# Will this change to a Trainium2 kernel pass its check?

The kernel runs 3 model parts in a row (granite350, mixerl, yuan) on the 8 cores of one Trainium2 chip. It is written with Tile and Bass and kept as a source tree under src/, which a build step joins into one file. The check builds it, runs it in the instruction-level simulator with the race detector on, and compares the outputs with a reference. The source before the change passes.

## The change

~~~diff
--- a/src/common/exchange.py
+++ b/src/common/exchange.py
@@ -3,10 +3,10 @@
 from src.common.types import ALL, I32
 class Exchange:
     def __init__(self, tc, stack, buffers, count):
-        self.tc, self.k = tc, 0
+        self.tc, self.k, self.coming = tc, 0, {}
         self.cc = stack.enter_context(tc.collective(replica_groups=ALL, shared_outs=[b[:] for b in buffers], sems=count))
     def send(self, out, src, **pattern):
-        sem = self._next()
+        sem = self.coming[out.tensor.name] = self._next()
         inc = self.cc.remote_dma_broadcast_einops(out, src, remote_sem=sem, **pattern)
         self.cc.wait_inc(sem, inc, acquire=[out])
     def gather_rows(self, out, src):
@@ -15,13 +15,14 @@
         self.send(out, src, repeat="R p f -> S p R f")
     def scatter(self, out, src):
         self.send(out[:], _flat(src[:], 1), rearrange="R p (S f) -> S p R f")
-    def pair(self, out, src):
-        sem = self._next()
-        out, src = (_flat(t, 1) for t in (out, src))
+    def pair(self, *transfers):
+        transfers = [(self._next(), *(_flat(t, 1) for t in each)) for each in transfers]
         for arm in self.tc.SwitchCoreId([mybir.EngineType.Pool], n=128):
             peer = get_cc_xor_peer_info(arm.logical % 128, 1)
-            self.cc.remote_dma(out.bitcast(I32), src.bitcast(I32), remote_sem=sem, pid=peer.peer_pid, routing_id=peer.peer_routing_id, dma_engine_mask=peer.peer_dma_mask)
-        self.cc.wait_inc(sem, bin(peer.peer_dma_mask).count("1"), acquire=[out])
+            for sem, out, src in transfers:
+                self.cc.remote_dma(out.bitcast(I32), src.bitcast(I32), remote_sem=sem, pid=peer.peer_pid, routing_id=peer.peer_routing_id, dma_engine_mask=peer.peer_dma_mask)
+        for sem, out, src in transfers:
+            self.cc.wait_inc(sem, bin(peer.peer_dma_mask).count("1"), acquire=[out])
     def gather(self, out, src):
         sem = self._next()
         for arm in self.tc.SwitchCoreId([mybir.EngineType.Pool], n=128):
--- a/src/common/warm.py
+++ b/src/common/warm.py
@@ -9,4 +9,11 @@
 def waiting(k, bank, count):
     with k.beats.section(f"warm{k.beats.k}") as S:
         beat(S, k.nc, k, bank, count)
+def coming(k, bank, out, count):
+    sem = k.ex.coming[out.name].sem
+    with k.beats.section(f"warm{k.beats.k}") as S:
+        for n in (3, 5, 7):
+            k.nc.tensor.wait_ge(sem, 2 * n)
+            keep(S, k.nc, k, bank, count)
+        beat(S, k.nc, k, bank, 1)
 
--- a/src/granite350/mlp.py
+++ b/src/granite350/mlp.py
@@ -65,17 +65,16 @@
     S.act.mark(nc.scalar.activation(m.part[other, half], bank[other, :], ACT.Copy, scale=C.RESIDUAL))
     S.dve.wait(S.pe, mark)
     S.dve.mark(nc.vector.scalar_tensor_tensor(m.x1[own, half], bank[own, :], C.RESIDUAL, m.x1[own, half], op0=ALU.mult, op1=ALU.add))
-def early(S, nc, k, fills):
+def early(S, nc, k, came):
     m, ar = k.g, k.arena
     ready = [S.dve.mark(nc.vector.tensor_copy(m.xT[0][:, 4 * h : 4 * h + 4, 64:128], m.xr[0][:, 4 * h : 4 * h + 4, :])) for h in range(2)]
-    fills[0]()
+    came()
     factors(S, nc, k)
     S.act.mark(nc.scalar.copy(m.xT[1][:, :, 0:64], m.xr[1][:]))
     S.leave(S.act, m.xT[1], m.xr[1])
     marks = products(S, nc, k, EARLY, "w_gate", ready)
     S.act.wait(S.dve, k.factors_ready)
     gated = gate(S, nc, k, EARLY, marks)
-    fills[1]()
     hid = up(S, nc, k, EARLY, products(S, nc, k, EARLY, "w_up"), gated)
     ready = [flip(S, nc, k, EARLY, n, hid[n], line, copy) for n, (line, copy) in enumerate(((S.act, nc.scalar.copy), (S.dve, nc.vector.tensor_copy)))]
     for n in range(2):
--- a/src/granite350/order.py
+++ b/src/granite350/order.py
@@ -24,17 +24,18 @@
     with k.beats.section("granite_own") as S:
         attention.run(S, nc, k)
         mixout.run(S, nc, k)
-    for out, src in ((g.xr[0], g.xs[0]), (g.xr[1], g.xs[1]), (g.fr, g.fo)):
-        ex.pair(out[:], src[:])
+    ex.pair((g.xr[0][:], g.xs[0][:]))
+    ex.pair((g.xr[1][:], g.xs[1][:]), (g.fr[:], g.fo[:]))
     k.stream.batch("y_in3", sent=(*g.xs, g.fo))
-    def first():
+    def came():
         mixer_fold.scale(S, nc, k)
         S.pool.wait(S.dve, S.dve.n)
         blank(S, nc, k.y.y0)
     with k.beats.section("granite_early") as S:
-        mlp.early(S, nc, k, (first, lambda: fold.scale(S, nc, k, 0)))
-    ex.pair(g.got[mlp.rows(mlp.EARLY, True), :], g.part[mlp.rows(mlp.EARLY, False), :])
+        mlp.early(S, nc, k, came)
+    ex.pair((g.got[mlp.rows(mlp.EARLY, True), :], g.part[mlp.rows(mlp.EARLY, False), :]))
     with k.beats.section("granite_late_gate") as S:
+        fold.scale(S, nc, k, 0)
         mlp.late_gate(S, nc, k)
     fold.section(k, 0, 1, scaled=True)
 
--- a/src/mixerl/order.py
+++ b/src/mixerl/order.py
@@ -29,8 +29,8 @@
         yuan_hidden.pad_weights(S, nc, k)
         for i in (6, 7):
             yuan_fold.diagonals(S, nc, k, i)
-    ex.pair(g.got[mlp.rows(mlp.LATE, True), :], g.part[mlp.rows(mlp.LATE, False), :])
-    warm.waiting(k, 5, 12)
+    ex.pair((g.got[mlp.rows(mlp.LATE, True), :], g.part[mlp.rows(mlp.LATE, False), :]))
+    warm.coming(k, 5, m.x2full, 6)
     k.stream.batch("y_in6", sent=(m.x2b,))
     with section("mixer_channels") as S:
         channels.first(S, nc, k)
~~~

## Review

Nothing has been read yet beyond the change itself, which alters pair, send, a new warm wait, and the order of the granite early section. How does the present exchange code allocate semaphores and wait for arrivals?

~~~text
$ cat -n src/common/exchange.py | sed -n '1,60p'
1	from concourse import mybir
2	from concourse.replica_groups import get_cc_xor_peer_info
3	from src.common.types import ALL, I32
4	class Exchange:
5	    def __init__(self, tc, stack, buffers, count):
6	        self.tc, self.k = tc, 0
7	        self.cc = stack.enter_context(tc.collective(replica_groups=ALL, shared_outs=[b[:] for b in buffers], sems=count))
8	    def send(self, out, src, **pattern):
9	        sem = self._next()
10	        inc = self.cc.remote_dma_broadcast_einops(out, src, remote_sem=sem, **pattern)
11	        self.cc.wait_inc(sem, inc, acquire=[out])
12	    def gather_rows(self, out, src):
13	        src = src[:].bitcast(I32)
14	        out, src = (_flat(t, n) for t, n in ((out[:].bitcast(I32), 2), (src, 1)))
15	        self.send(out, src, repeat="R p f -> S p R f")
16	    def scatter(self, out, src):
17	        self.send(out[:], _flat(src[:], 1), rearrange="R p (S f) -> S p R f")
18	    def pair(self, out, src):
19	        sem = self._next()
20	        out, src = (_flat(t, 1) for t in (out, src))
21	        for arm in self.tc.SwitchCoreId([mybir.EngineType.Pool], n=128):
22	            peer = get_cc_xor_peer_info(arm.logical % 128, 1)
23	            self.cc.remote_dma(out.bitcast(I32), src.bitcast(I32), remote_sem=sem, pid=peer.peer_pid, routing_id=peer.peer_routing_id, dma_engine_mask=peer.peer_dma_mask)
24	        self.cc.wait_inc(sem, bin(peer.peer_dma_mask).count("1"), acquire=[out])
25	    def gather(self, out, src):
26	        sem = self._next()
27	        for arm in self.tc.SwitchCoreId([mybir.EngineType.Pool], n=128):
28	            core = arm.logical % 128
29	            rank = core % 8
30	            if rank:
31	                peer = get_cc_xor_peer_info(core, rank)
32	                self.cc.remote_dma(out[:, rank - 1, :], src, remote_sem=sem, pid=peer.peer_pid, routing_id=peer.peer_routing_id, dma_engine_mask=peer.peer_dma_mask)
33	            else:
34	                masks = [get_cc_xor_peer_info(core + r, r).peer_dma_mask for r in range(1, 8)]
35	                self.cc.wait_inc(sem, sum(bin(m).count("1") for m in masks), acquire=[out])
36	    def _next(self):
37	        self.k += 1
38	        return self.cc.sems[self.k - 1]
39	def _flat(ap, dims):
40	    names = "abcd"[: len(ap.shape) - 1]
41	    kept, merged = names[: dims - 1], names[dims - 1 :]
42	    return ap.rearrange(f"p {' '.join(names)} -> p {' '.join(kept)} ({' '.join(merged)})") if len(merged) > 1 else ap
~~~

Lines 36 to 38 of src/common/exchange.py give each transfer the next entry of cc.sems, and lines 18 to 24 put one transfer and one wait in each pair. What stands around the changed wait in src/mixerl/order.py?

~~~text
$ cat -n src/mixerl/order.py | sed -n '1,75p'
1	from src.common import warm
2	from src.granite350 import mlp
3	from src.granite350.config import EARLY
4	from src.mixerl import channels, hand, output, tokens
5	from src.mixerl import config as C
6	from src.yuan import fold as yuan_fold
7	from src.yuan import hidden as yuan_hidden
8	def run(k):
9	    nc, g, m, ex, section = k.nc, k.g, k.m, k.ex, k.beats.section
10	    own = dict(rearrange="R (j i) (S f) -> S (i R) j f", sizes={"i": 16})
11	    with section("mixer_hand") as S:
12	        mlp.output(S, nc, k, mlp.EARLY)
13	        hand.run(S, nc, k)
14	    ex.send(m.ht[:], m.hn[0:EARLY, :], **own)
15	    ex.send(m.xt[:], g.y0[0:EARLY, :], **own)
16	    with section("granite_late_up") as S:
17	        mlp.late_up(S, nc, k)
18	        S.pool.mark(nc.gpsimd.tensor_copy(k.consts.ident32[:], k.consts.ident[:]))
19	        S.leave(S.pool, k.consts.ident, k.consts.ident32)
20	    k.stream.batch("m_down", sent=(m.hn, g.y0))
21	    with section("mixer_tokens") as S:
22	        tokens.run(S, nc, k)
23	    ex.gather_rows(m.x2full, m.x2b)
24	    yuan_fold.section(k, 1, 2)
25	    with section("granite_late_down") as S:
26	        mlp.late_down(S, nc, k)
27	    yuan_fold.section(k, 2, 3)
28	    with section("yuan_pad") as S:
29	        yuan_hidden.pad_weights(S, nc, k)
30	        for i in (6, 7):
31	            yuan_fold.diagonals(S, nc, k, i)
32	    ex.pair(g.got[mlp.rows(mlp.LATE, True), :], g.part[mlp.rows(mlp.LATE, False), :])
33	    warm.waiting(k, 5, 12)
34	    k.stream.batch("y_in6", sent=(m.x2b,))
35	    with section("mixer_channels") as S:
36	        channels.first(S, nc, k)
37	    for j in C.FIRST:
38	        ex.scatter(m.got[j], m.part[j])
39	    k.stream.batch("y_in7", sent=m.part[0:2])
40	    with section("mixer_last") as S:
41	        scaled = yuan_fold.scale(S, nc, k, 4)
42	        channels.last(S, nc, k)
43	        mlp.output(S, nc, k, mlp.LATE)
44	        S.dve.wait(S.act, scaled)
45	        yuan_fold.add(S, nc, k, 4)
46	    with section("mixer_output") as S:
47	        output.first(S, nc, k)
48	    ex.gather_rows(m.y1[0], m.y1o[0])
49	    k.stream.batch("y_down2", sent=m.y1o[0:1])
50	    with section("mixer_down2") as S:
51	        channels.down(S, nc, k, 2)
52	    ex.scatter(m.got[2], m.part[2])
53	    with section("yuan_fold5") as S:
54	        yuan_fold.run(S, nc, k, (5,))
55	        yuan_fold.on_pe(S, nc, k, 6, (0, 1, 2), S.act, nc.scalar.copy)
56	        yuan_fold.on_pe(S, nc, k, 7, (3, 6, 7), S.dve, nc.vector.tensor_copy)
~~~

Lines 36 to 38 of src/common/exchange.py give each transfer its own entry of cc.sems, in the order of issue. What does src/common/warm.py do at present, and on which engine and bank?

~~~text
$ cat -n src/common/warm.py | sed -n '1,30p'
1	def keep(S, nc, k, bank, count):
2	    for _ in range(count):
3	        nc.tensor.matmul(k.arena.bank(bank)[:, 0:256], lhsT=k.consts.ident[:], rhs=k.consts.zeros[:], start=True, stop=True)
4	def beat(S, nc, k, bank, count):
5	    keep(S, nc, k, bank, count)
6	    c = k.consts
7	    S.pe.mark(nc.tensor.matmul(k.arena.bank(bank)[:, 0:128], lhsT=c.ident[:], rhs=c.ident[:], start=True, stop=True))
8	    S.leave(S.pe, c.ident, c.zeros, k.arena.pairs[bank // 2])
9	def waiting(k, bank, count):
10	    with k.beats.section(f"warm{k.beats.k}") as S:
11	        beat(S, k.nc, k, bank, count)
~~~

Lines 1 to 11 of src/common/warm.py put the warm matmuls on nc.tensor, and line 33 of src/mixerl/order.py issues them with bank 5. Hazards so far: the new wait reads a semaphore that wait_inc also handles, fold.scale changes its place, and xr[1] and fr share a switch. In which Tile file is the collective's wait_inc with an acquire argument defined?

~~~text
$ grep -rnE 'def wait_inc|def collective\(|class TileCollective|class CollectiveSem|class .*Collective|def inc_expected|class MonotonicSemaphore' lib/concourse
(library or docs, not printed)
~~~

The list gave no view of how src uses semaphores directly. Where in src do raw waits, semaphore clears and raw increments appear, so that the new wait_ge of nc.tensor can be placed beside them?

~~~text
$ grep -rnE 'wait_ge|sem_clear|\.sem\b|then_inc|coming|warm\.|tensor\.name|out\.name|x2full' src
src/common/section.py:3:        self.eng, self.sem, self.n, self.met = eng, sem, 0, {}
src/common/section.py:5:        inst.then_inc(self.sem, 1)
src/common/section.py:13:            self.eng.wait_ge(line.sem, n)
src/common/section.py:27:                self.done.setdefault((line.sem, line.n), [])
src/common/section.py:31:            self.done.setdefault((line.sem, line.n), []).extend(t[:] for t in tensors)
src/common/stream.py:20:                        eng.dma_start(out=out, in_=src).then_inc(sem, 16)
src/setup.py:43:    buffers = [g.kall, g.vall, *g.xr, g.fr, g.got, m.xt, m.ht, m.x2full, *m.got, *m.y1, *y.got, y.y0, *y.y2]
src/granite350/front.py:31:    warm.beat(S, nc, k, 5, 18)
src/granite350/front.py:54:    warm.keep(S, nc, k, 5, 8)
src/granite350/front.py:58:    warm.keep(S, nc, k, 5, 22)
src/granite350/mixout.py:41:            warm.keep(S, nc, k, 0, 5)
src/granite350/mixout.py:44:            warm.keep(S, nc, k, 0, 16)
src/granite350/attention.py:8:    warm.keep(S, nc, k, 6, 6)
src/granite350/attention.py:12:        warm.keep(S, nc, k, 6, zeros)
src/mixerl/order.py:23:    ex.gather_rows(m.x2full, m.x2b)
src/mixerl/order.py:33:    warm.waiting(k, 5, 12)
src/mixerl/plan.py:24:        x2full=recv(9728, "x2full", [128, 8, 420]),
src/mixerl/channels.py:10:        last = nc.vector.bn_aggr(m.small[:, 16 * j : 16 * j + 2], m.x2full[:, :, 384 + 12 * j : 396 + 12 * j].bitcast(F32))
src/mixerl/channels.py:13:    warm.keep(S, nc, k, 5, 12)
src/mixerl/channels.py:19:    src = m.x2full[:, :, 128 * j : 128 * j + 128]
src/mixerl/channels.py:74:    S.leave(S.dve, m.x2full, m.hT, m.small, *ar.pairs[0:2], *m.hj)
~~~

src/mixerl/channels.py lines 10 and 74 show that x2full is read by nc.vector.bn_aggr and left by S.dve, away from the new PE wait. Lines 603 and 727 of lib/concourse/tile.py are the context class and its wait. Does the wait leave, subtract or clear the count that the new PE wait reads?

~~~text
$ cat -n lib/concourse/tile.py | sed -n '683,762p'
(library or docs, not printed)
~~~

Lines 727 to 762 of lib/concourse/tile.py describe arrivals as counts on a slot: on a slot that is not a kept one, and without block_collective, the wait marker runs nothing itself, and later accesses to the buffers in acquire wait for the arrivals; no subtraction is described. src/common/section.py lines 3 to 31 hold the marks and waits of a section. What orders one section against the next, and in what way does Tile see the instructions and semaphores of a section that holds the new wait?

~~~text
$ cat -n src/common/section.py | sed -n '1,70p'
1	class Line:
2	    def __init__(self, eng, sem):
3	        self.eng, self.sem, self.n, self.met = eng, sem, 0, {}
4	    def mark(self, inst):
5	        inst.then_inc(self.sem, 1)
6	        self.n += 1
7	        return self.n
8	    def settle(self, inst):
9	        self.wait(self, self.mark(inst))
10	        return self.n
11	    def wait(self, line, n):
12	        if n > self.met.get(line, 0):
13	            self.eng.wait_ge(line.sem, n)
14	            self.met[line] = n
15	class Section:
16	    def __init__(self, tc, sems, name):
17	        self.tc, self.name, self.done = tc, name, {}
18	        nc = tc.nc
19	        self.pe, self.act, self.dve, self.pool = (Line(e, s) for e, s in zip((nc.tensor, nc.scalar, nc.vector, nc.gpsimd), sems))
20	    def __enter__(self):
21	        self.body = self.tc.tile_critical(name=self.name, done=self.done)
22	        self.body.__enter__()
23	        return self
24	    def __exit__(self, *exc):
25	        for line in (self.pe, self.act, self.dve, self.pool):
26	            if line.n:
27	                self.done.setdefault((line.sem, line.n), [])
28	        return self.body.__exit__(*exc)
29	    def leave(self, line, *tensors):
30	        if line.n:
31	            self.done.setdefault((line.sem, line.n), []).extend(t[:] for t in tensors)
32	class Beats:
33	    def __init__(self, tc):
34	        self.tc, self.k = tc, 0
35	        self.sets = [[tc.alloc_semaphore(f"{e}{i}") for e in ("pe", "act", "dve", "pool")] for i in range(2)]
36	    def section(self, name):
37	        self.k += 1
38	        return Section(self.tc, self.sets[self.k % 2], name)
~~~

src/common/section.py lines 3 to 38 wrap each section in tile_critical with two alternating sets of semaphores. The new waits at 6, 10 and 14 look like partial counts, and may be met by increments of different cores. What does lib/concourse/race_detector.pyi name for races, waits and increments?

~~~text
$ grep -rnE 'class |race|wait|inc' lib/concourse/race_detector.pyi
(library or docs, not printed)
~~~

lib/concourse/race_detector.pyi names SemaphoreRace at line 42 but its lines listed here do not state its rule. src/granite350/order.py line 39 calls fold.section with scaled=True, so scale runs earlier, and the change moves fold.scale(0) into granite_late_gate. What do scale, add and section in src/yuan/fold.py read, write and mark?

~~~text
$ cat -n src/yuan/fold.py | sed -n '1,70p'
1	from src.common.types import ACT, ALU
2	def run(S, nc, k, blocks):
3	    for i in blocks:
4	        S.dve.wait(S.act, scale(S, nc, k, i))
5	        add(S, nc, k, i)
6	def _halves(k, i):
7	    w = k.stream.tiles[f"y_in{i}"]
8	    return w, *(w[:, a : a + 2, :].rearrange("p a n -> p (a n)") for a in (0, 2))
9	def scale(S, nc, k, i):
10	    w, _, second = _halves(k, i)
11	    done = S.act.mark(nc.scalar.activation(second, second, ACT.Copy, scale=k.g_y[:, 8 + i : 9 + i]))
12	    S.leave(S.act, w, k.consts.cols)
13	    return done
14	def add(S, nc, k, i):
15	    w, first, second = _halves(k, i)
16	    S.dve.mark(nc.vector.scalar_tensor_tensor(first, first, k.g_y[:, i : i + 1], second, op0=ALU.mult, op1=ALU.add))
17	    S.leave(S.dve, w, k.consts.cols)
18	def diagonals(S, nc, k, i):
19	    ident = k.consts.ident
20	    for h in range(2):
21	        S.pool.settle(nc.gpsimd.tensor_scalar(k.y.diag[i % 2][:, h, :], ident[:], k.g_y[:, 8 * h + i : 8 * h + i + 1], None, op0=ALU.mult))
22	    S.leave(S.pool, k.y.diag[i % 2], ident, k.consts.cols)
23	def on_pe(S, nc, k, i, banks, line, copy):
24	    w, first, second = _halves(k, i)
25	    diag = k.y.diag[i % 2]
26	    marks = []
27	    for n, bank in enumerate(banks):
28	        cols = slice(512 * n, min(512 * n + 512, 1376))
29	        out = k.arena.bank(bank)[:, 0 : cols.stop - cols.start]
30	        for h, half in enumerate((first, second)):
31	            last = nc.tensor.matmul(out, lhsT=diag[:, h, :], rhs=half[:, cols], start=h == 0, stop=h == 1)
32	        marks.append((out, cols, S.pe.mark(last)))
33	    for out, cols, mark in marks:
34	        line.wait(S.pe, mark)
35	        line.mark(copy(first[:, cols], out))
36	    pairs = [k.arena.pairs[p] for p in sorted({b // 2 for b in banks})]
37	    S.leave(S.pe, w, diag, *pairs)
38	    S.leave(line, w, *pairs)
39	def section(k, a, b, scaled=False):
40	    with k.beats.section(f"yuan_fold{a}") as S:
41	        for i in range(a, b):
42	            add(S, k.nc, k, i) if scaled else run(S, k.nc, k, (i,))
~~~

src/yuan/fold.py lines 9 to 13 list w under act. How does src/setup.py size the slots and fix the instruction order?

~~~text
$ cat -n src/setup.py | sed -n '1,75p'
1	from types import SimpleNamespace
2	from src.common.arena import CONST, RECV, Arena, Region
3	from src.common.consts import Consts
4	from src.common.exchange import Exchange
5	from src.common.section import Beats
6	from src.common.stream import Stream
7	from src.common.types import BF
8	from src.granite350 import config as granite_config
9	from src.granite350 import plan as granite_plan
10	from src.mixerl import plan as mixer_plan
11	from src.yuan import plan as yuan_plan
12	def build(tc, ins, stack):
13	    nc = tc.nc
14	    k = SimpleNamespace(nc=nc)
15	    k.arena = ar = Arena(nc, stack)
16	    k.w = {n.removeprefix("granite350_"): v for n, v in ins.items() if n.startswith("granite350_")}
17	    mw = {n.removeprefix("mixerl_"): v for n, v in ins.items() if n.startswith("mixerl_")}
18	    yw = {n.removeprefix("yuan_"): v for n, v in ins.items() if n.startswith("yuan_")}
19	    k.g, k.m, k.y = granite_plan.tensors(ar), mixer_plan.tensors(ar), yuan_plan.tensors(ar)
20	    region = Region(ar, CONST, RECV)
21	    k.consts = c = Consts(region, granite_config.BIG)
22	    k.cos, k.sin = region("cos", [128, 32], BF, 2), region("sin", [128, 32], BF, 2)
23	    k.g_t, k.b_t, k.b_dn = (region(n, [128, 128], BF, 2) for n in ("g_t", "b_t", "b_dn"))
24	    k.b_c16 = region("b_c16", [128, 8], BF, 2)
25	    k.rows = {"g_t": (k.g_t, mw["g_t0"]), "b_t": (k.b_t, mw["b_t0"]), "b_dn": (k.b_dn, mw["b_c0down"])}
26	    k.g_a, k.g_m = (c.gain(k.w[n], granite_plan.ORDER) for n in ("g_a", "g_m"))
27	    k.g_c, k.b_c = (c.gain(mw[n], "(p k) -> p k") for n in ("g_c0", "b_c0"))
28	    k.b_tu, k.b_td, k.b_up, k.g_y = (c.turned(v) for v in (mw["b_tu0"], mw["b_td0"], mw["b_c0up"], yw["g_m"]))
29	    k.ss1, k.r1, k.ss2, k.r2 = (k.g.small[:, i : i + 1] for i in range(4))
30	    k.stream = Stream(ar, tc)
31	    granite_plan.loads(k.stream, k.w)
32	    mixer_plan.loads(k.stream, mw, "m_up")
33	    granite_plan.loads_down(k.stream, k.w)
34	    yuan_plan.loads_in(k.stream, yw, range(0, 2))
35	    mixer_plan.loads(k.stream, mw, "m_tok")
36	    yuan_plan.loads_in(k.stream, yw, range(2, 4))
37	    mixer_plan.loads(k.stream, mw, "m_down")
38	    yuan_plan.loads_in(k.stream, yw, range(4, 8))
39	    yuan_plan.loads_down(k.stream, yw)
40	    k.beats = Beats(tc)
41	    k.sems = {n: tc.alloc_semaphore(f"in_{n}") for n in ("x", "cos", "sin", "gains", "late", "rows", *k.rows)}
42	    g, m, y = k.g, k.m, k.y
43	    buffers = [g.kall, g.vall, *g.xr, g.fr, g.got, m.xt, m.ht, m.x2full, *m.got, *m.y1, *y.got, y.y0, *y.y2]
44	    stack.enter_context(tc.manual_schedule())
45	    k.ex = Exchange(tc, stack, buffers, 26)
46	    return k
~~~

src/setup.py lines 44 and 45 keep traced order through manual_schedule and take 26 slots. The lines of src/granite350/mlp.py which hold late_gate and the end of early were not read. Do any of those lines depend on the mark that the moved fold.scale makes on act?

~~~text
$ cat -n src/granite350/mlp.py | sed -n '80,135p'
80	    ready = [flip(S, nc, k, EARLY, n, hid[n], line, copy) for n, (line, copy) in enumerate(((S.act, nc.scalar.copy), (S.dve, nc.vector.tensor_copy)))]
81	    for n in range(2):
82	        evacuate(S, nc, k, EARLY, n, down(S, nc, k, EARLY, n, ready))
83	    S.leave(S.pe, m.hidT, *m.hid, k.consts.ident, *[k.stream.tiles[f"w_down{h}"] for h in range(2)], *ar.pairs)
84	    S.leave(S.dve, m.xT[0], m.xr[0], m.x1, m.hidT, *m.hid, *m.sg, m.small, *ar.pairs)
85	    S.leave(S.act, m.part, m.hidT, m.small, *ar.pairs)
86	def late_gate(S, nc, k):
87	    gate(S, nc, k, LATE, products(S, nc, k, LATE, "w_gate"))
88	def late_up(S, nc, k):
89	    m, ar = k.g, k.arena
90	    hid = up(S, nc, k, LATE, products(S, nc, k, LATE, "w_up"), (0, 0))
91	    for n in range(2):
92	        flip(S, nc, k, LATE, n, hid[n], S.act, nc.scalar.copy)
93	    S.leave(S.pe, *m.hid, k.consts.ident, ar.pairs[2])
94	    S.leave(S.dve, *m.hid, *m.sg, m.small, ar.pairs[1])
95	    S.leave(S.act, m.hidT, ar.pairs[2])
96	def late_down(S, nc, k):
97	    m, ar = k.g, k.arena
98	    for n in range(2):
99	        evacuate(S, nc, k, LATE, n, down(S, nc, k, LATE, n))
100	    S.leave(S.pe, m.hidT, *[k.stream.tiles[f"w_down{h}"] for h in range(2)], ar.pairs[3])
101	    S.leave(S.act, m.part, ar.pairs[3])
102	    S.leave(S.dve, m.x1, ar.pairs[3])
103	def output(S, nc, k, e):
104	    m, own = k.g, rows(e, True)
105	    k.y0_ready = []
106	    for n, (line, eng) in enumerate(((S.dve, nc.vector), ((S.pool, nc.gpsimd), (S.dve, nc.vector))[e])):
107	        half = slice(512 * n, 512 * n + 512)
108	        k.y0_ready.append((line, line.settle(eng.tensor_tensor(m.y0[own, half], m.got[own, half], m.x1[own, half], op=ALU.add))))
109	        S.leave(line, m.y0, m.got, m.x1)
~~~

mlp.py lines 80 to 109 use no act mark of the moved scale. The rule of SemaphoreRace stays open. What do the stub comments of race_detector.pyi say of how increments are credited to a wait?

~~~text
$ cat -n lib/concourse/race_detector.pyi | sed -n '112,190p'
(library or docs, not printed)
~~~

The lines of race_detector.pyi name update_semaphore and on_remote_dma_received but do not state the rule for a partial count. The size of the broadcast's increment also stays open. Does the run report the PE wait on the x2full slot, or does the changed kernel get through?

## Verdict

1. The change lets PE wait on the x2full slot at 6, 10 and 14, each wait followed by warm matmuls, joins two pair sends in one switch, and moves fold.scale(0) to granite_late_gate.
2. fold.scale: src/yuan/fold.py line 12 leaves w under act, so Tile orders the later add (line 42) in its own section. src/granite350/mlp.py lines 80 to 87 use no mark of it. Closed.
3. Pair: src/common/exchange.py lines 36 to 38 still give each transfer its own slot, and each wait acquires its own tile. The sends of xr[1] and fr now share one switch, and both sources stand in the calls after granite_own.
4. Deadlock: setup.py line 44 keeps traced order, and src/mixerl/order.py sends x2full at line 23, before the warm section at line 33. A hang would need an increment below 14; its size was not read. Open, weighed as unlikely.
5. Bank 5: warm.py lines 3 to 8 leave its pair under PE, and mlp.py lines 93 and 95 leave pairs[2] under PE and act, so Tile orders the matmuls after those uses.
6. Weightiest: before, wait_inc made readers wait for the full count. Now PE waits for part of a count that several cores' sends raise, with nothing ordering them; any mix of arrivals can meet 6 or 10. The detector's exact rule was not found, so this is open, but SemaphoreRace likely fires there.

Forecast: semaphore race.

## The check

~~~text
tile_stack_granite350_mixerl_yuan.py: 42 modules, 1473 lines
E   concourse.bass_interp.WorkerRaceCondition: Worker process crashed during simulation: 2 (exit code 1), 3 (exit code 1), 6 (exit code 1), 7 (exit code 1), 8 (exit code 1)
E   Worker 2 raised bass_rust.SemaphoreRace: PE (I-9330) waits for semaphore $142 collective_8_88 >= 6, which can be met by core 6 (I-1869) (incremented it to 2), core 1 (I-1869) (incremented it to 4), core 3 (I-1869) (incremented it to 6) and also by core 7 (I-1869) (incremented it to 8), core 4 (I-1869) (incremented it to 10), core 5 (I-1869) (incremented it to 12): on hardware the wait may pass after either.
E   (The other workers' errors are in this exception's `raised`, and on stderr.)
1 failed
~~~

## Finding the cause

The run raised SemaphoreRace on PE at the wait for 6, with increments of 2 from six named cores, so the open question is settled and the kernel fails. Which values and instructions do the other workers report in check.log, and does the count show an end at 14 or 16?

~~~text
$ grep -rnE 'SemaphoreRace|RaceCondition|incremented it to' check.log
29:bass_rust.SemaphoreRace: PE (I-9330) waits for semaphore $142 collective_8_88 >= 6, which can be met by core 6 (I-1869) (incremented it to 2), core 3 (I-1869) (incremented it to 4), core 7 (I-1869) (incremented it to 6) and also by core 1 (I-1869) (incremented it to 8), core 4 (I-1869) (incremented it to 10), core 5
43:bass_rust.SemaphoreRace: PE (I-9330) waits for semaphore $142 collective_8_88 >= 6, which can be met by core 6 (I-1869) (incremented it to 2), core 1 (I-1869) (incremented it to 4), core 3 (I-1869) (incremented it to 6) and also by core 7 (I-1869) (incremented it to 8), core 4 (I-1869) (incremented it to 10), core 5
59:bass_rust.SemaphoreRace: core 7 (I-1869) increments semaphore 142:collective_8_88 from 6 to 8 and is ordered neither after PE (I-9330)'s wait for it >= 6 nor after core 6 (I-1869) (incremented it to 2), core 3 (I-1869) (incremented it to 4), core 5 (I-1869) (incremented it to 6), which that wait counted: on hardware
73:bass_rust.SemaphoreRace: PE (I-9330) waits for semaphore $142 collective_8_88 >= 6, which can be met by core 6 (I-1869) (incremented it to 2), core 3 (I-1869) (incremented it to 4), core 7 (I-1869) (incremented it to 6) and also by core 4 (I-1869) (incremented it to 10), core 5 (I-1869) (incremented it to 12), core 
87:bass_rust.SemaphoreRace: PE (I-9330) waits for semaphore $142 collective_8_88 >= 6, which can be met by core 6 (I-1869) (incremented it to 2), core 7 (I-1869) (incremented it to 4), core 3 (I-1869) (incremented it to 6) and also by core 4 (I-1869) (incremented it to 10), core 5 (I-1869) (incremented it to 12), core 
101:E   concourse.bass_interp.WorkerRaceCondition: Worker process crashed during simulation: 2 (exit code 1), 3 (exit code 1), 6 (exit code 1), 7 (exit code 1), 8 (exit code 1)
102:E   Worker 2 raised bass_rust.SemaphoreRace: PE (I-9330) waits for semaphore $142 collective_8_88 >= 6, which can be met by core 6 (I-1869) (incremented it to 2), core 1 (I-1869) (incremented it to 4), core 3 (I-1869) (incremented it to 6) and also by core 7 (I-1869) (incremented it to 8), core 4 (I-1869) (incremen
~~~

The run raised SemaphoreRace at the partial wait for 6. A wait for the full count needs the value that the broadcast verb of the collective returns. Where does lib/concourse/tile.py define that verb and its return type?

~~~text
$ grep -rnE 'remote_dma_broadcast_einops|remote_sem_inc\(|-> int:' lib/concourse/tile.py
(library or docs, not printed)
~~~

The worker message names PE at the value 6 and increments of 2 per core. What do the first PE instructions of src/mixerl/channels.py do after the warm section, and do they need x2full in full anyway?

~~~text
$ cat -n src/mixerl/channels.py | sed -n '1,45p'
1	from src.common import norms, transpose, warm
2	from src.common.matmul import accumulate
3	from src.common.types import ACT, BF, F32
4	from src.mixerl import config as C
5	from src.yuan import fold as yuan_fold
6	NORM_BANKS = (6, 7, 0)
7	def factors(S, nc, k):
8	    m, c = k.m, k.consts
9	    for j in range(C.TILES):
10	        last = nc.vector.bn_aggr(m.small[:, 16 * j : 16 * j + 2], m.x2full[:, :, 384 + 12 * j : 396 + 12 * j].bitcast(F32))
11	    came = S.dve.mark(last)
12	    S.pe.wait(S.dve, came)
13	    warm.keep(S, nc, k, 5, 12)
14	    S.pool.wait(S.dve, came)
15	    var = m.small[:, 0 : 16 * C.TILES].rearrange("p (j s) -> p j s", s=16)[:, :, 1]
16	    S.dve.wait(S.pool, norms.rsqrt(S, nc, var, var, 1.0, C.EPS, c.half[:].broadcast_to((128, C.TILES))))
17	def apply(S, nc, k, j):
18	    m = k.m
19	    src = m.x2full[:, :, 128 * j : 128 * j + 128]
20	    return S.dve.mark(norms.apply(nc, m.hj[j][:].rearrange("p (c f) -> p c f", c=8), src, m.small[:, 16 * j : 16 * j + 2]))
21	def turn(S, nc, k, j, normed):
22	    m, c = k.m, k.consts
23	    S.pe.wait(S.dve, normed)
24	    out = k.arena.bank(NORM_BANKS[j]).bitcast(BF)
25	    cols = m.hj[j][:].rearrange("p (q i) -> p i q", i=8)
26	    t = transpose.blocks(S, nc, c.ident, [out[:, 128 * i : 128 * i + 128] for i in range(8)], [cols[:, i, :] for i in range(8)])
27	    line, copy = ((S.act, nc.scalar.copy), (S.dve, nc.vector.tensor_copy))[j > 0]
28	    line.wait(S.pe, t)
29	    k.hT_ready[j] = (line, line.mark(copy(m.hT[:, :, 128 * j : 128 * j + 128], out.rearrange("p (i t) -> p i t", i=8))))
30	def up(S, nc, k, group):
31	    m, ar = k.m, k.arena
32	    w = k.stream.tiles["m_up"]
33	    for j in group:
34	        S.pe.wait(*k.hT_ready[j])
35	    cols = slice(128 * group[0], 128 * group[-1] + 128)
36	    k.gelu_done = []
37	    for n in range(4):
38	        out = ar.bank(n)[:, 0 : 128 * len(group)]
39	        t = accumulate(S, nc, out, [(w[:, i, 128 * n : 128 * n + 128], m.hT[:, i, cols]) for i in range(8)])
40	        S.act.wait(S.pe, t)
41	        k.gelu_done.append(S.act.mark(nc.scalar.activation(m.gc[:, n, cols], out, ACT.Gelu_apprx_tanh, bias=m.b_up[:, n : n + 1])))
42	def down(S, nc, k, j):
43	    m, ar = k.m, k.arena
44	    w = k.stream.tiles["m_down"]
45	    for mark in k.gelu_done:
~~~

Line 1009 of lib/concourse/tile.py returns the increment of a broadcast as an int; check.log names the wait for 6 and, at line 59, an increment from 6 to 8 that is not ordered with it. channels.py lines 10 to 13 read x2full on DVE before PE goes on. Does a PE wait for the full count, with matmuls on both sides, pass the check?

The message names PE at the wait for semaphore collective_8_88 >= 6, in the loop that the change adds to src/common/warm.py as coming. That semaphore is the slot of gather_rows for m.x2full, which src/mixerl/order.py sends before the warm section. Each sending core raises it by 2 in one broadcast, and no order stands between the cores: worker 2 saw cores 6, 1 and 3 make the 6, while cores 7, 4 and 5 could have made it too. check.log line 59 shows the other face, core 7 raising 6 to 8 unordered with that wait. The steps 10 and 14 in the loop are likewise fixed counts of unordered increments. Before the change, PE read no count of this slot here, and wait_inc announced the full increment that send receives.

~~~diff
--- a/src/common/exchange.py
+++ b/src/common/exchange.py
@@ -6,9 +6,10 @@
         self.tc, self.k, self.coming = tc, 0, {}
         self.cc = stack.enter_context(tc.collective(replica_groups=ALL, shared_outs=[b[:] for b in buffers], sems=count))
     def send(self, out, src, **pattern):
-        sem = self.coming[out.tensor.name] = self._next()
+        sem = self._next()
         inc = self.cc.remote_dma_broadcast_einops(out, src, remote_sem=sem, **pattern)
         self.cc.wait_inc(sem, inc, acquire=[out])
+        self.coming[out.tensor.name] = sem.sem, inc
     def gather_rows(self, out, src):
         src = src[:].bitcast(I32)
         out, src = (_flat(t, n) for t, n in ((out[:].bitcast(I32), 2), (src, 1)))
--- a/src/common/warm.py
+++ b/src/common/warm.py
@@ -10,10 +10,9 @@
     with k.beats.section(f"warm{k.beats.k}") as S:
         beat(S, k.nc, k, bank, count)
 def coming(k, bank, out, count):
-    sem = k.ex.coming[out.name].sem
+    sem, inc = k.ex.coming[out.name]
     with k.beats.section(f"warm{k.beats.k}") as S:
-        for n in (3, 5, 7):
-            k.nc.tensor.wait_ge(sem, 2 * n)
-            keep(S, k.nc, k, bank, count)
-        beat(S, k.nc, k, bank, 1)
+        keep(S, k.nc, k, bank, 2 * count)
+        k.nc.tensor.wait_ge(sem, inc)
+        beat(S, k.nc, k, bank, count)
 
~~~

The kernel likely passes: the PE wait takes the same full count that send announces, so every increment of the slot is needed to meet it and none can come after it. Twelve warm matmuls run before the wait, and the rest run once the rows have arrived.

~~~text
tile_stack_granite350_mixerl_yuan.py: 42 modules, 1473 lines
Relative error of output 0 in the simulator: 1.542e-03
Relative error of output 1 in the simulator: 3.785e-03
Relative error of output 2 in the simulator: 4.882e-03
1 passed
~~~

The fix was run again with one part left out at a time (lines of the changed kernel):
- src/common/exchange.py:9: not needed, the check passes without it.
- src/common/exchange.py:12: needed; without it: E   TypeError: cannot unpack non-iterable bass_rust.CollectiveSemaphoreHandle object
- src/common/warm.py:13: needed; without it: E   AttributeError: 'tuple' object has no attribute 'sem'
- src/common/warm.py:15: needed; without it: E   concourse.bass_interp.WorkerRaceCondition: Worker process crashed during simulation: 1 (exit code 1), 4 (exit code 1), 6 (exit code 1)

What is left of the fix, which passes:

~~~diff
--- a/src/common/exchange.py
+++ b/src/common/exchange.py
@@ -9,6 +9,7 @@
         sem = self.coming[out.tensor.name] = self._next()
         inc = self.cc.remote_dma_broadcast_einops(out, src, remote_sem=sem, **pattern)
         self.cc.wait_inc(sem, inc, acquire=[out])
+        self.coming[out.tensor.name] = sem.sem, inc
     def gather_rows(self, out, src):
         src = src[:].bitcast(I32)
         out, src = (_flat(t, n) for t, n in ((out[:].bitcast(I32), 2), (src, 1)))
--- a/src/common/warm.py
+++ b/src/common/warm.py
@@ -10,10 +10,9 @@
     with k.beats.section(f"warm{k.beats.k}") as S:
         beat(S, k.nc, k, bank, count)
 def coming(k, bank, out, count):
-    sem = k.ex.coming[out.name].sem
+    sem, inc = k.ex.coming[out.name]
     with k.beats.section(f"warm{k.beats.k}") as S:
-        for n in (3, 5, 7):
-            k.nc.tensor.wait_ge(sem, 2 * n)
-            keep(S, k.nc, k, bank, count)
-        beat(S, k.nc, k, bank, 1)
+        keep(S, k.nc, k, bank, 2 * count)
+        k.nc.tensor.wait_ge(sem, inc)
+        beat(S, k.nc, k, bank, count)
 
~~~

## Why

In src/common/warm.py the change's coming function makes PE wait for 6, 10 and 14 on the semaphore of the gather_rows send into m.x2full. Each core named in worker 2's message raises collective_8_88 by 2. That worker raised SemaphoreRace at the wait for 6: by its message cores 6, 1 and 3 can meet it, and cores 7, 4 and 5 also. The version that waits once, for the increment that the broadcast in send returns, passed; leaving out the fix's part at warm.py line 15 brought back a WorkerRaceCondition. The printed messages name the wait for 6, so the runs do not isolate 10 and 14.

In these runs, a PE wait for part of a count raised by several unordered cores failed, while the full-count wait, and the earlier warm section without that wait, passed.

Read before the verdict: src/common/exchange.py:1-60, src/mixerl/order.py:1-75, src/common/warm.py:1-30, lib/concourse/tile.py:683-762, src/common/section.py:1-70, src/yuan/fold.py:1-70, src/setup.py:1-75, src/granite350/mlp.py:80-135, lib/concourse/race_detector.pyi:112-190.
